# Will this change to a Trainium2 kernel pass its check?

The kernel runs 3 model parts in a row (dcn, ernie, nllbd) on the 8 cores of one Trainium2 chip. It is written with Tile and Bass and kept as a source tree under src/, which a build step joins into one file. The check builds it, runs it in the instruction-level simulator with the race detector on, and compares the outputs with a reference. The source before the change passes.

## The change

~~~diff
--- a/src/common/arena.py
+++ b/src/common/arena.py
@@ -1,29 +1,29 @@
 import math
 from concourse import mybir
 BANKS, BANK_BYTES = 8, 2048
-SBUF_BYTES = 212_000
+SBUF_BYTES = 212_480
 ALIGN = 64
 def size_of(shape, dtype):
     return -(-math.prod(shape[1:]) * mybir.dt.size(dtype) // ALIGN) * ALIGN
-def pack(buffers, order):
-    spans = []
-    for name, shape, dtype, first, last in buffers:
-        spans.append((order.index(first), order.index(last), size_of(shape, dtype), name))
+def pack(buffers, order, beside):
+    at = {stage: (i, i) for i, stage in enumerate(order)}
+    at |= {stage: (at[a][0], at[b][0]) for stage, (a, b) in beside.items()}
+    spans = [(at[first][0], at[last][1], size_of(shape, dtype), name) for name, shape, dtype, first, last in buffers]
     placed, offsets = [], {}
     for a, b, size, name in sorted(spans, key=lambda s: (s[0] - s[1], -s[2])):
-        at = 0
+        place = 0
         for lo, hi in sorted((o, o + n) for x, y, n, o in placed if not (y < a or b < x)):
-            if at + size <= lo:
+            if place + size <= lo:
                 break
-            at = max(at, hi)
-        placed.append((a, b, size, at))
-        offsets[name] = at
-        assert at + size <= SBUF_BYTES, f"SBUF plan: {name} ends at {at + size}"
+            place = max(place, hi)
+        placed.append((a, b, size, place))
+        offsets[name] = place
+        assert place + size <= SBUF_BYTES, f"SBUF plan: {name} ends at {place + size}"
     return offsets
 class Arena:
-    def __init__(self, tc, sbuf, psum, buffers, order):
+    def __init__(self, tc, sbuf, psum, buffers, order, beside):
         self.tc, self.sbuf, self.psum = tc, sbuf, psum
-        self.offsets = pack(buffers, order)
+        self.offsets = pack(buffers, order, beside)
         self.shapes = {b[0]: (b[1], b[2]) for b in buffers}
         self.count = 0
     def sb(self, name):
--- a/src/common/exchange.py
+++ b/src/common/exchange.py
@@ -2,6 +2,8 @@
 from concourse import bass
 from src.common.config import CORES
 from src.common.routes import pair_arms, rank_arms, rank_of, to_partner, to_rank
+IN_FLIGHT = 2
+ARRIVAL = 3000
 def engines(mask):
     return bin(mask).count("1")
 def some(mask, n):
@@ -10,20 +12,30 @@
     return out
 class Exchange:
     def __init__(self, tc, collective):
-        self.tc, self.cc, self.free = tc, collective, list(collective.sems)
+        self.tc, self.cc, self.free, self.reading = tc, collective, list(collective.sems), []
+    def _sent(self, slot, n, sources):
+        self.reading.append((slot, n, sources))
+        if len(self.reading) > IN_FLIGHT:
+            self._settle(1)
+    def _settle(self, count):
+        for slot, n, sources in self.reading[:count]:
+            self.cc.wait_inc(slot, n, acquire_for_writing=sources, block_collective=True)
+        del self.reading[:count]
     def to_partner(self, dst, src):
-        sem, n = self.free.pop(), 0
+        sem, read, n = self.free.pop(), self.free.pop(), 0
         for arm in pair_arms(self.tc):
             to = to_partner(arm)
             n = engines(to.mask)
-            self.cc.remote_dma(dst, src, remote_sem=sem, pid=to.pid, routing_id=to.rid, dma_engine_mask=to.mask)
-        self.cc.wait_inc(sem, n, acquire=[dst])
+            self.cc.remote_dma(dst, src, remote_sem=sem, pid=to.pid, routing_id=to.rid, dma_engine_mask=to.mask, local_sem=read)
+        self._sent(read, n, [src])
+        self.cc.wait_inc(sem, n, acquire=[dst], expected_ns=ARRIVAL)
     def to_all(self, dst, src, pattern):
-        sem = self.free.pop()
-        n = self.cc.remote_dma_broadcast_einops(dst, src, remote_sem=sem, repeat=pattern)
-        self.cc.wait_inc(sem, n, acquire=[dst])
+        sem, read = self.free.pop(), self.free.pop()
+        n = self.cc.remote_dma_broadcast_einops(dst, src, remote_sem=sem, repeat=pattern, local_sem=read)
+        self._sent(read, self.tc.nc.gpsimd.remote_dma_broadcast_local_sem_inc, [src])
+        self.cc.wait_inc(sem, n, acquire=[dst], expected_ns=ARRIVAL)
     def to_ranks(self, pieces_of, targets_of, per, acquire):
-        sem = self.free.pop()
+        sem, read = self.free.pop(), self.free.pop()
         senders = [sum(r in targets_of(s) for s in range(CORES)) for r in range(CORES)]
         for arm in rank_arms(self.tc):
             me, used, transfers = rank_of(arm), 0, []
@@ -32,12 +44,16 @@
                 used |= mask
                 pieces = [([s], [bass.Dst(d, rid=way.rid, pnc=way.pid, write_sem=sem.sem)]) for s, d in pieces_of(me)]
                 transfers.append(bass.RemoteDMATransfer(dma_engine_mask=mask, pieces=pieces))
-            if transfers:
-                self.cc.remote_dma_fused(transfers)
+            self.cc.remote_dma_fused(transfers, local_sem=read)
             if senders[me]:
-                self.cc.wait_inc(sem, senders[me] * per, acquire=acquire)
+                self.cc.wait_inc(sem, senders[me] * per, acquire=acquire, expected_ns=ARRIVAL)
+        self._sent(read, per * len(targets_of(0)), [s for s, _ in pieces_of(0)])
+    def finish(self):
+        self._settle(len(self.reading))
 @contextmanager
 def open_exchange(tc, buffers, n):
     with tc.collective(replica_groups=[list(range(CORES))], shared_outs=[b[:] for b in buffers], sems=n) as cc:
-        yield Exchange(tc, cc)
+        ex = Exchange(tc, cc)
+        yield ex
+        ex.finish()
 
--- a/src/dcn/plan.py
+++ b/src/dcn/plan.py
@@ -16,21 +16,21 @@
     ("dcn.xe", (EXTRA, D), BF, "start", "start"),
     ("dcn.x0", (P, 2 * HT, POS), BF, "start", "dcn.c2"),
     ("dcn.x1", half, BF, "dcn.c0", "dcn.c2"),
-    ("dcn.x2", half, BF, "dcn.c1", "dcn.c2"),
+    ("dcn.x2", half, BF, "dcn.c1", "dcn.d2"),
     ("dcn.x3", half, BF, "dcn.c2", "dcn.d3"),
-    ("dcn.h1", (P, D1_TILES, POS), BF, "dcn.d1a", "dcn.d2"),
-    ("dcn.h2", half, BF, "dcn.d2", "dcn.d3"),
+    ("dcn.h1", (P, D1_TILES, POS), BF, "dcn.d1a", "dcn.d3"),
+    ("dcn.h2", half, BF, "dcn.d2", "ernie.enter"),
     ("dcn.cross0", (P, 2, POS), F32, "dcn.c0", "dcn.c2"),
     ("dcn.cross1", (P, 2, POS), F32, "dcn.c0", "dcn.c2"),
     ("dcn.xc", half, F32, "dcn.c2", "dcn.out"),
     ("dcn.sq", half, BF, "dcn.c2", "dcn.out"),
-    ("dcn.stat", (P, 2, POS), F32, "dcn.c2", "dcn.out"),
+    ("dcn.stat", (P, 2, POS), F32, "dcn.c2", "ernie.enter"),
     ("dcn.work", (P, 4, POS), F32, "dcn.c2", "dcn.out"),
     ("dcn.xn2", half, F32, "dcn.c2", "dcn.out"),
     ("dcn.deep", half, F32, "dcn.d3", "dcn.out"),
     ("dcn.bias", (P, HT), F32, "dcn.d3", "dcn.out"),
     ("dcn.y", half, BF, "dcn.d3", "last"),
-    ("dcn.ynat", (P, 2, HALF), BF, "dcn.out", "dcn.out"),
+    ("dcn.ynat", (P, 2, HALF), BF, "dcn.out", "ernie.qkv"),
 ] + VECTORS.buffers("start", "dcn.out")
 SHARED = [
     ("dcn.x1p", half, BF, "start", "last"),
--- a/src/ernie/plan.py
+++ b/src/ernie/plan.py
@@ -20,17 +20,17 @@
     t = BLOCK * len(PHASES[ph])
     attn, o, mlp, down, out = STAGES[ph]
     return [
-        (f"ernie.mix{ph}", (P, len(PHASES[ph]), HEADS, BLOCK), BF, attn, o),
+        (f"ernie.mix{ph}", (P, len(PHASES[ph]), HEADS, BLOCK), BF, attn, mlp),
         (f"ernie.x2{ph}", (P, HT, t), F32, o, down),
         (f"ernie.sq{ph}", (P, HT, t), BF, o, o),
-        (f"ernie.s{ph}", (P, sent(t)), F32, o, mlp),
+        (f"ernie.s{ph}", (P, sent(t)), F32, o, down),
         (f"ernie.r{ph}", (P, 3, t), F32, mlp, mlp),
         (f"ernie.h{ph}", (P, 2 * HT, t), BF, mlp, mlp),
-        (f"ernie.hid{ph}", (P, HID, t), BF, mlp, down),
-        *((f"ernie.th{ph}{i}", (P, 512), F32, mlp, mlp) for i in range(2)),
-        *((f"ernie.g{ph}{i}", (P, 512), F32, mlp, mlp) for i in range(2)),
+        (f"ernie.hid{ph}", (P, HID, t), BF, mlp, out),
+        *((f"ernie.th{ph}{i}", (P, 432), BF, mlp, mlp) for i in range(2)),
+        *((f"ernie.g{ph}{i}", (P, 432), F32, mlp, mlp) for i in range(2)),
         (f"ernie.y{ph}", (P, HT, t), BF, down, out),
-        (f"ernie.nat{ph}", (96, -(-t // 96), HALF), BF, out, out),
+        (f"ernie.nat{ph}", (96, -(-t // 96), HALF), BF, out, "ernie.attn_b" if ph == "a" else "last"),
     ]
 def shared_of(ph):
     t = BLOCK * len(PHASES[ph])
@@ -47,20 +47,20 @@
     ("ernie.key", (P, QUARTERS, BLOCK), F32, "start", "start"),
     ("ernie.mask", (P, 3, QUARTERS, BLOCK), BF, "start", "ernie.attn_b"),
     ("ernie.one", (1, 1), F32, "start", "ernie.qkv"),
-    ("ernie.sent", (P, sent(TOKENS)), F32, "ernie.enter", "ernie.qkv"),
+    ("ernie.sent", (P, sent(TOKENS)), F32, "ernie.enter", "ernie.o_a"),
     ("ernie.sq", (P, HT, TOKENS), BF, "ernie.enter", "ernie.enter"),
     ("ernie.rstd", (P, 3, TOKENS), F32, "ernie.qkv", "ernie.qkv"),
     ("ernie.rcol", (96, 2), F32, "ernie.qkv", "ernie.qkv"),
     *((f"ernie.qb{i}", (P, 2, TOKENS), BF, "ernie.qkv", "ernie.qkv") for i in range(2)),
     *((f"ernie.t{i}", (P, 2, TOKENS), F32, "ernie.qkv", "ernie.qkv") for i in range(4)),
     ("ernie.q", (P, QUARTERS, HEADS, BLOCK), BF, "ernie.qkv", "ernie.attn_b"),
-    ("ernie.k", (P, TOKENS), BF, "ernie.qkv", "ernie.qkv"),
-    ("ernie.v", (96, 2, E), BF, "ernie.qkv", "ernie.qkv"),
+    ("ernie.k", (P, TOKENS), BF, "ernie.qkv", "ernie.o_a"),
+    ("ernie.v", (96, 2, E), BF, "ernie.qkv", "ernie.o_a"),
     *((f"ernie.p{i}", (P, QUARTERS * 192), BF, *ATTN) for i in range(3)),
     *((f"ernie.pt{i}", (P, 6, HEADS * BLOCK), BF, *ATTN) for i in range(2)),
     *small_buffers("ernie", 3, *ATTN),
     *per_phase("a"), *per_phase("b"),
-    ("ernie.hand", (P, HT, BLOCK // 2), BF, "ernie.out_a", "ernie.out_a"),
+    ("ernie.hand", (P, HT, BLOCK // 2), BF, "ernie.out_a", "ernie.attn_b"),
 ] + VECTORS.buffers("start", "ernie.o_b")
 SHARED = [
     ("ernie.sentp", (P, sent(TOKENS)), F32, "start", "last"),
--- a/src/nllbd/attention.py
+++ b/src/nllbd/attention.py
@@ -51,5 +51,5 @@
     for hd in range(2):
         rows = slice(hd * E, (hd + 1) * E)
         nc.vector.tensor_scalar(out=mix[rows, :], in0=out[rows, hd, :], scalar1=VECTORS.col(st, bias)[rows, :], scalar2=None, op0=ALU.add)
-    st.ex.to_all(st.t[to][:], mix[:], "R p f -> S p R f")
+    st.ex.to_all(st.t[to], mix[:], "R p f -> S p R f")
 
--- a/src/nllbd/ffn.py
+++ b/src/nllbd/ffn.py
@@ -6,7 +6,7 @@
 def out_projection(st, banks, w, mix, to):
     y = st.arena.sb("nllbd.y")
     project(st, banks, st.t[mix], f"nllbd_w_{w}", f"nllbd_b_{w}", y)
-    st.ex.to_all(st.t[to][:], y[:], "R p f -> S p R f")
+    st.ex.to_all(st.t[to], y[:], "R p f -> S p R f")
     residual(st, to)
 def up(st, banks):
     h, w, hid = norm(st, banks, "m"), st.t["nllbd_w_up"], st.arena.sb("nllbd.hid")
@@ -19,7 +19,7 @@
     hid, w, y = st.t["nllbd.hidall"], st.t["nllbd_w_down"], st.arena.sb("nllbd.y")
     linear(st, banks, 1, range(FT * UP), lambda k, n: w[:, k, :], lambda k: hid[:, k // UP, k % UP, :], T,
            lambda n0, ps: st.nc.scalar.activation(out=y[:], in_=ps[:, 0, :], func=ACT.Identity, bias=VECTORS.col(st, "nllbd_b_down")), name="down")
-    st.ex.to_all(st.t["nllbd.y3"][:], y[:], "R p f -> S p R f")
+    st.ex.to_all(st.t["nllbd.y3"], y[:], "R p f -> S p R f")
     residual(st, "nllbd.y3")
 def store(st, banks, out):
     nc, xb, nat = st.nc, st.t["nllbd.xb"], st.arena.sb("nllbd.nat")
--- a/src/nllbd/norm.py
+++ b/src/nllbd/norm.py
@@ -12,7 +12,7 @@
     st.t["nllbd.x"], st.t["nllbd.xb"] = x, xb
 def residual(st, name):
     x, xb = st.t["nllbd.x"], st.arena.sb("nllbd.xb")
-    st.nc.vector.tensor_tensor(out=x[:], in0=x[:], in1=st.t[name][:], op=ALU.add)
+    st.nc.vector.tensor_tensor(out=x[:], in0=x[:], in1=st.t[name], op=ALU.add)
     st.nc.scalar.copy(out=xb[:], in_=x[:])
     st.t["nllbd.xb"] = xb
 def norm(st, banks, which):
--- a/src/nllbd/plan.py
+++ b/src/nllbd/plan.py
@@ -41,8 +41,13 @@
 ] + VECTORS.buffers("start", OUT)
 SHARED = [
     ("nllbd.xin", (P, CORES, HT, BLOCK // 2), BF, "start", "last"),
-    *((f"nllbd.{n}", (P, CORES, T), BF, "start", "last") for n in ("mix1", "y1", "mix2", "y2", "y3")),
     ("nllbd.hidall", (P, CORES, UP, T), BF, "start", "last"),
 ]
+REUSED = {"nllbd.mix1": ("dcn.h1p", 0), "nllbd.y1": ("dcn.h1p", 1), "nllbd.mix2": ("dcn.x1p", 0), "nllbd.y2": ("dcn.x2p", 0), "nllbd.y3": ("dcn.h2p", 0)}
 EXCHANGES = 7
+def reuse(st):
+    n = CORES * T
+    for name, (old, at) in REUSED.items():
+        flat = st.t[old][:].rearrange("p n t -> p (n t)")
+        st.t[name] = flat[:, at * n:(at + 1) * n].rearrange("p (r t) -> p r t", r=CORES)
 
--- a/src/schedule.py
+++ b/src/schedule.py
@@ -17,11 +17,13 @@
 from src.nllbd import norm as nllbd_norm
 from src.nllbd import plan as nllbd
 from src.nllbd.config import VECTORS as NLLBD_VECTORS
-ORDER = ["first", "start", *dcn.STAGES, *ernie.ENTRY, nllbd.MEMORY, *ernie.STAGES["a"], *nllbd.STAGES, *ernie.STAGES["b"], "last"]
+ORDER = ["first", "start", *dcn.STAGES, *ernie.ENTRY, nllbd.MEMORY, *ernie.STAGES["a"], *ernie.STAGES["b"], "last"]
+BESIDE = {stage: (ernie.STAGES["b"][0], ernie.STAGES["b"][-1]) for stage in nllbd.STAGES}
 LOADS = [*dcn.LOADS, *ernie.LOADS, *nllbd.LOADS]
 SHARED = [*dcn.SHARED, *ernie.SHARED, *nllbd.SHARED]
 BUFFERS = [*consts.BUFFERS, *rsqrt.BUFFERS, *dcn.BUFFERS, *ernie.BUFFERS, *nllbd.BUFFERS, *SHARED, *(load.buffer for load in LOADS)]
 EXCHANGES = dcn.EXCHANGES + 1 + ernie.EXCHANGES + nllbd.EXCHANGES
+SLOTS = 2 * EXCHANGES
 def run(st):
     tc, nc = st.tc, st.nc
     st.pid = nc.partition_id()
@@ -29,7 +31,7 @@
     y0 = nc.dram_tensor("y0_staged", [1024, D], BF)[:, :]
     y1 = nc.dram_tensor("y1_staged", [768, D], BF)[:, :]
     with tc.sbuf_pool(name="arena", bufs=1) as sbuf, tc.psum_pool(name="banks", bufs=1) as psum:
-        st.arena = Arena(tc, sbuf, psum, BUFFERS, ORDER)
+        st.arena = Arena(tc, sbuf, psum, BUFFERS, ORDER, BESIDE)
         st.stream = Stream(st, LOADS)
         load.start(st)
         st.stream.issue("start")
@@ -44,7 +46,8 @@
         for name, *_ in SHARED:
             st.t[name] = st.arena.sb(name)
             shared.append(st.t[name])
-        with exchange.open_exchange(tc, [*shared, y0, y1], EXCHANGES) as ex:
+        nllbd.reuse(st)
+        with exchange.open_exchange(tc, [*shared, y0, y1], SLOTS) as ex:
             st.ex = ex
             layer_1(st, y0)
             layer_2(st, y1)
~~~

## Review

The change alters the arena packer, the semaphore use of the exchange, the lifetimes in the plans of dcn and ernie, and the shared buffers of nllbd. What is the layer order in the schedule, and where do the stages of nllbd run against those of ernie b?

~~~text
$ cat -n src/schedule.py | sed -n '74,140p'
74	def layer_2(st, y1):
75	    main, side = Banks(st.arena, range(4)), Banks(st.arena, (4, 5))
76	    st.stream.issue("dcn.out")
77	    memory.start(st)
78	    enter.enter(st, 4)
79	    st.stream.issue("ernie.enter")
80	    qkv.qkv(st, main, side)
81	    memory.memory(st, Banks(st.arena, (6, 7)))
82	    st.stream.issue("ernie.attn_a")
83	    count = [0]
84	    for ph in "ab":
85	        attention.attention(st, ph, count, side)
86	        oproj.oproj(st, main, 4, ph)
87	        mlp.gate_up(st, main, ph, *((6, 12) if ph == "a" else (3, 3)))
88	        mlp.down(st, main, ph)
89	        ernie_out.send_out(st, side, ph, y1)
90	        if ph == "a":
91	            ernie_out.hand_over(st)
92	            layer_3(st)
93	def layer_3(st):
94	    banks = Banks(st.arena, (6, 7))
95	    nllbd_norm.start(st)
96	    nllbd_attention.self_attention(st, banks)
97	    ffn.out_projection(st, banks, "o", "nllbd.mix1", "nllbd.y1")
98	    nllbd_attention.cross_attention(st, banks)
99	    ffn.out_projection(st, banks, "co", "nllbd.mix2", "nllbd.y2")
100	    ffn.up(st, banks)
101	    ffn.down(st, banks)
102	    ffn.store(st, banks, st.outs[2])
~~~

How does the arena allocate a tile: one Tile tile per name at a fixed offset?

~~~text
$ cat -n src/common/arena.py | sed -n '1,80p'
1	import math
2	from concourse import mybir
3	BANKS, BANK_BYTES = 8, 2048
4	SBUF_BYTES = 212_000
5	ALIGN = 64
6	def size_of(shape, dtype):
7	    return -(-math.prod(shape[1:]) * mybir.dt.size(dtype) // ALIGN) * ALIGN
8	def pack(buffers, order):
9	    spans = []
10	    for name, shape, dtype, first, last in buffers:
11	        spans.append((order.index(first), order.index(last), size_of(shape, dtype), name))
12	    placed, offsets = [], {}
13	    for a, b, size, name in sorted(spans, key=lambda s: (s[0] - s[1], -s[2])):
14	        at = 0
15	        for lo, hi in sorted((o, o + n) for x, y, n, o in placed if not (y < a or b < x)):
16	            if at + size <= lo:
17	                break
18	            at = max(at, hi)
19	        placed.append((a, b, size, at))
20	        offsets[name] = at
21	        assert at + size <= SBUF_BYTES, f"SBUF plan: {name} ends at {at + size}"
22	    return offsets
23	class Arena:
24	    def __init__(self, tc, sbuf, psum, buffers, order):
25	        self.tc, self.sbuf, self.psum = tc, sbuf, psum
26	        self.offsets = pack(buffers, order)
27	        self.shapes = {b[0]: (b[1], b[2]) for b in buffers}
28	        self.count = 0
29	    def sb(self, name):
30	        shape, dtype = self.shapes[name]
31	        tag = name.replace(".", "_")
32	        return self.sbuf.tile(list(shape), dtype, name=tag, tag=tag, offset=self.offsets[name])
33	    def ps(self, bank, shape, dtype, name="ps"):
34	        assert math.prod(shape[1:]) * mybir.dt.size(dtype) <= (BANKS - bank) * BANK_BYTES
35	        self.count += 1
36	        tag = f"{name}_{self.count}"
37	        return self.psum.tile(list(shape), dtype, name=tag, tag=tag, offset=bank * BANK_BYTES)
38	class Banks:
39	    def __init__(self, arena, banks):
40	        self.arena, self.banks, self.at = arena, list(banks), 0
41	    def take(self, shape, dtype, name="acc"):
42	        bank = self.banks[self.at % len(self.banks)]
43	        self.at += 1
44	        return self.arena.ps(bank, shape, dtype, name)
~~~

The changed exchange settles a read after two more sends, or at the end of the block. Hazards to close: a source rewritten before its late wait, bytes of dcn tiles reused by nllbd, pack order, and local counts. Which lines send?

~~~text
$ grep -rnE 'ex\.to_(all|ranks|partner)|EXCHANGES|\.free|wait_inc' src
src/ernie/mlp.py:33:            st.ex.to_partner(hidp[:, at, :], hid[:, at, :])
src/ernie/plan.py:71:EXCHANGES = 2 + QUARTERS + 2 + 2 + 4 + 2
src/ernie/enter.py:19:    st.ex.to_partner(st.t["ernie.sentp"][:], sent[:])
src/ernie/attention.py:47:    st.ex.to_partner(st.t[f"ernie.mix{ph}p"][:, at, :, :], mix[:, at, :, :])
src/ernie/qkv.py:68:    st.ex.to_ranks(pieces, lambda rank: [2 * g + rank % 2 for g in range(PAIRS)], 4, acquire=[kall[:], vall[:]])
src/ernie/out.py:20:    st.ex.to_ranks(pieces, lambda rank: [0], 8, acquire=[staged])
src/ernie/out.py:24:    st.ex.to_all(st.t["nllbd.xin"][:], hand[:], "R p n f -> S p R n f")
src/ernie/oproj.py:18:    st.ex.to_partner(st.t[f"ernie.s{ph}p"][:], sent[:])
src/nllbd/plan.py:47:EXCHANGES = 7
src/nllbd/attention.py:54:    st.ex.to_all(st.t[to][:], mix[:], "R p f -> S p R f")
src/nllbd/ffn.py:9:    st.ex.to_all(st.t[to][:], y[:], "R p f -> S p R f")
src/nllbd/ffn.py:17:    st.ex.to_all(st.t["nllbd.hidall"][:], hid[:], "R p n f -> S p R n f")
src/nllbd/ffn.py:22:    st.ex.to_all(st.t["nllbd.y3"][:], y[:], "R p f -> S p R f")
src/schedule.py:24:EXCHANGES = dcn.EXCHANGES + 1 + ernie.EXCHANGES + nllbd.EXCHANGES
src/schedule.py:47:        with exchange.open_exchange(tc, [*shared, y0, y1], EXCHANGES) as ex:
src/dcn/norm.py:17:    st.ex.to_partner(st.t["dcn.statp"][:], stat[:])
src/dcn/cross.py:21:        st.ex.to_partner(st.t[f"dcn.x{i + 1}p"][:], new[:])
src/dcn/plan.py:42:EXCHANGES = 6
src/dcn/deep.py:16:    st.ex.to_partner(st.t["dcn.h1p"][:, n0:n0 + 4, :], h1[:, n0:n0 + 4, :])
src/dcn/deep.py:22:    st.ex.to_partner(st.t["dcn.h2p"][:], h2[:])
src/dcn/out.py:18:    st.ex.to_ranks(pieces, lambda rank: [0], 8, acquire=[staged])
src/common/exchange.py:13:        self.tc, self.cc, self.free = tc, collective, list(collective.sems)
src/common/exchange.py:15:        sem, n = self.free.pop(), 0
src/common/exchange.py:20:        self.cc.wait_inc(sem, n, acquire=[dst])
src/common/exchange.py:22:        sem = self.free.pop()
src/common/exchange.py:24:        self.cc.wait_inc(sem, n, acquire=[dst])
src/common/exchange.py:26:        sem = self.free.pop()
src/common/exchange.py:38:                self.cc.wait_inc(sem, senders[me] * per, acquire=acquire)
~~~

Where does the library define the collective object with its local semaphore argument, the acquire for writing and the flag that blocks the collective?

~~~text
$ grep -rnE 'acquire_for_writing|block_collective|remote_dma_broadcast_local_sem_inc|expected_ns|def remote_dma' lib/concourse
(library or docs, not printed)
~~~

The arena gives each name one tag. How do the nllbd attention functions allocate nllbd.mix and write it before the send?

~~~text
$ cat -n src/nllbd/attention.py | sed -n '1,60p'
1	from concourse import mybir
2	from src.common.config import ACT, ALU, BF, F32, P
3	from src.common.linear import linear
4	from src.common.softmax import BIG, Softmax
5	from src.nllbd.config import E, FT, MEM, SCALE, T, VECTORS
6	from src.nllbd.norm import norm
7	def start(st):
8	    mask = st.t["nllbd.mask"] = st.arena.sb("nllbd.mask")
9	    st.nc.gpsimd.memset(mask[:], 0.0)
10	    st.nc.gpsimd.affine_select(out=mask[:], in_=mask[:], compare_op=ALU.is_ge, fill=BIG, base=0, pattern=[[-1, T]], channel_multiplier=1)
11	def project(st, banks, h, w, bias, out):
12	    linear(st, banks, 1, range(FT), lambda k, n: st.t[w][:, k, :], lambda k: h[:, k, :], T,
13	           lambda n0, ps: st.nc.scalar.activation(out=out[:], in_=ps[:, 0, :], func=ACT.Identity, bias=VECTORS.col(st, bias)), name="proj")
14	def self_attention(st, banks):
15	    nc, sb = st.nc, st.arena.sb
16	    h = norm(st, banks, "a")
17	    q, k, v = sb("nllbd.q"), sb("nllbd.k"), sb("nllbd.v")
18	    project(st, banks, h, "nllbd_w_q", "nllbd_b_q", q)
19	    project(st, banks, h, "nllbd_w_k", "nllbd_b_k", k)
20	    ps = banks.take([T, P], F32, "v")
21	    for i in range(FT):
22	        nc.tensor.matmul(ps[:], lhsT=h[:, i, :], rhs=st.t["nllbd_w_v"][:, i, :], start=i == 0, stop=i == FT - 1)
23	    nc.vector.tensor_copy(out=v[:], in_=ps[:])
24	    attend(st, banks, q, k, lambda m: v[:], T, st.t["nllbd.mask"], "nllbd_b_v", "nllbd.mix1")
25	def cross_attention(st, banks):
26	    h = norm(st, banks, "c")
27	    q = st.arena.sb("nllbd.q")
28	    project(st, banks, h, "nllbd_w_cq", "nllbd_b_cq", q)
29	    cv = st.t["nllbd.cv"]
30	    attend(st, banks, q, st.t["nllbd.ck"], lambda m: cv[:, m, :], MEM, None, "nllbd_b_cv", "nllbd.mix2")
31	def attend(st, banks, q, k, value, keys, mask, bias, to):
32	    nc, sb = st.nc, st.arena.sb
33	    softmax = st.t.setdefault("nllbd.softmax", Softmax(st, "nllbd", 2, SCALE))
34	    probs, pt, mix = sb("nllbd.p"), sb("nllbd.pt"), sb("nllbd.mix")
35	    tiles = -(-keys // P)
36	    width = keys // tiles
37	    for hd in range(2):
38	        rows = slice(hd * E, (hd + 1) * E)
39	        ps = banks.take([T, keys], F32, "s")
40	        if mask is not None:
41	            nc.tensor.matmul(ps[:], lhsT=st.consts.ident[:T, :T], rhs=mask[:], start=True, stop=False)
42	        nc.tensor.matmul(ps[:], lhsT=q[rows, :], rhs=k[rows, :], start=mask is None, stop=True)
43	        diag = softmax(ps[:], (probs[:, hd, :keys], ps[:]), T)
44	        tp = banks.take([P, tiles, T], F32, "pt")
45	        for m in range(tiles):
46	            nc.tensor.matmul(tp[:width, m, :], lhsT=probs[:, hd, m * width:(m + 1) * width], rhs=diag, start=m == 0, stop=True, skip_group_check=True)
47	        nc.vector.tensor_copy(out=pt[:width, :tiles, hd, :], in_=tp[:width, :, :])
48	    out = banks.take([P, 2, T], F32, "av")
49	    for m in range(tiles):
50	        nc.tensor.matmul(out[:], lhsT=value(m), rhs=pt[:width, m, :, :], start=m == 0, stop=m == tiles - 1)
51	    for hd in range(2):
52	        rows = slice(hd * E, (hd + 1) * E)
53	        nc.vector.tensor_scalar(out=mix[rows, :], in0=out[rows, hd, :], scalar1=VECTORS.col(st, bias)[rows, :], scalar2=None, op0=ALU.add)
54	    st.ex.to_all(st.t[to][:], mix[:], "R p f -> S p R f")
~~~

Lines 34 and 53 to 54 allocate, write and send nllbd.mix twice, with one y1 send between, so mix1's wait comes after the second mix is allocated. The grep pointed to lib/concourse/tile.py 607 to 806. What does Tile demand of sources, local semaphores and waits?

~~~text
$ cat -n lib/concourse/tile.py | sed -n '600,679p'
(library or docs, not printed)
~~~

The block of tile.py goes on beyond line 679. How do the slot object and wait_inc use acquire_for_writing, block_collective and expected_ns?

~~~text
$ cat -n lib/concourse/tile.py | sed -n '680,759p'
(library or docs, not printed)
~~~

The same block of tile.py goes on beyond line 759. Does a wait with block_collective hold the queue on Pool?

~~~text
$ cat -n lib/concourse/tile.py | sed -n '760,839p'
(library or docs, not printed)
~~~

Tile tracks nothing about the completion of a send with a local slot: the announced wait is what makes a later writer wait for the source read. A wait for everything sent on the slot has to execute before the next ring reset, and the first send in an If or Switch arm brings one. What kind of arms does routes.py use?

~~~text
$ cat -n src/common/routes.py | sed -n '1,80p'
1	from concourse.libnrt import PhysicalAddress, get_dma_mask_from_physical, logical_to_physical_core_id
2	from src.common.config import CORES, POOL
3	PAIR_ARMS, RANK_ARMS = 128, 256
4	class Route:
5	    def __init__(self, arm, phys):
6	        here = int(arm) % 128
7	        pa = PhysicalAddress.from_phys(phys, node_id=arm.node_id_4)
8	        assert phys // CORES == here // CORES
9	        self.pid, self.rid, self.mask = pa.pnc, pa.rid, get_dma_mask_from_physical(here, phys)
10	def to_partner(arm):
11	    return Route(arm, (int(arm) % 128) ^ 1)
12	def to_rank(arm, rank):
13	    first = arm.logical - arm.logical % CORES
14	    return Route(arm, logical_to_physical_core_id(first + rank, arm.node_id_4, trn_type="TRN2"))
15	def rank_of(arm):
16	    return arm.logical % CORES
17	def pair_arms(tc):
18	    return tc.SwitchCoreId([POOL], n=PAIR_ARMS)
19	def rank_arms(tc):
20	    return tc.SwitchCoreId([POOL], n=RANK_ARMS)
~~~

routes.py line 18 to 20 gives core-id switches, which bring no ring reset of their own. How do out_projection, up and down allocate nllbd.y and nllbd.hid?

~~~text
$ cat -n src/nllbd/ffn.py | sed -n '1,45p'
1	from src.common.config import ACT, BF, P
2	from src.common.linear import linear
3	from src.nllbd.attention import project
4	from src.nllbd.config import FT, T, UP, VECTORS
5	from src.nllbd.norm import norm, residual
6	def out_projection(st, banks, w, mix, to):
7	    y = st.arena.sb("nllbd.y")
8	    project(st, banks, st.t[mix], f"nllbd_w_{w}", f"nllbd_b_{w}", y)
9	    st.ex.to_all(st.t[to][:], y[:], "R p f -> S p R f")
10	    residual(st, to)
11	def up(st, banks):
12	    h, w, hid = norm(st, banks, "m"), st.t["nllbd_w_up"], st.arena.sb("nllbd.hid")
13	    def evacuate(n0, ps):
14	        for j in range(ps.shape[1]):
15	            st.nc.scalar.activation(out=hid[:, n0 + j, :], in_=ps[:, j, :], func=ACT.Relu, bias=VECTORS.col(st, "nllbd_b_up", n0 + j))
16	    linear(st, banks, UP, range(FT), lambda k, n: w[:, k, n * P:(n + 1) * P], lambda k: h[:, k, :], T, evacuate, name="up")
17	    st.ex.to_all(st.t["nllbd.hidall"][:], hid[:], "R p n f -> S p R n f")
18	def down(st, banks):
19	    hid, w, y = st.t["nllbd.hidall"], st.t["nllbd_w_down"], st.arena.sb("nllbd.y")
20	    linear(st, banks, 1, range(FT * UP), lambda k, n: w[:, k, :], lambda k: hid[:, k // UP, k % UP, :], T,
21	           lambda n0, ps: st.nc.scalar.activation(out=y[:], in_=ps[:, 0, :], func=ACT.Identity, bias=VECTORS.col(st, "nllbd_b_down")), name="down")
22	    st.ex.to_all(st.t["nllbd.y3"][:], y[:], "R p f -> S p R f")
23	    residual(st, "nllbd.y3")
24	def store(st, banks, out):
25	    nc, xb, nat = st.nc, st.t["nllbd.xb"], st.arena.sb("nllbd.nat")
26	    ps = banks.take([T, FT * P], BF, "y2")
27	    for k in range(FT):
28	        nc.tensor.transpose(ps[:, k * P:(k + 1) * P], xb[:, k, :], st.consts.ident[:])
29	    nc.scalar.copy(out=nat[:], in_=ps[:])
30	    nc.sync.dma_start(out=out[:, :], in_=nat[:])
~~~

mix is allocated again at attention.py 34 before mix1's late wait, and y likewise at ffn.py 7. Which docs lines tell whether an announced wait counts as a use of the tile?

~~~text
$ grep -rnE 'acquire_for_writing|last use|BassTileRelease|Deadlock detected' docs/trainium-docs/programming-models
(library or docs, not printed)
~~~

The docs grep showed that a release depends on each accessor, and that, in a region that fixes an engine's order, the build stops when the slot that some instruction is to take can be freed by nothing but an instruction written after it for the same engine. 02-tile.md lines 206 and 246 speak of written order and releases. How does the pipeline order an older tile's release before a new tile's first write?

~~~text
$ cat -n docs/trainium-docs/programming-models/02-tile.md | sed -n '200,262p'
(library or docs, not printed)
~~~

The diagram shows a release that depends on each accessor. The open point is how the second allocations of nllbd.mix and nllbd.y meet the late waits: does the build find the cycle?

## Verdict

1. The change gives each send a local slot and waits for its source read after two further sends, as a Pool wait traced after the newest send; the reads still open at the end are settled by finish. Before, Tile itself tracked the send's completion.
2. The sends run hand, mix1, y1, mix2: hand from src/ernie/out.py 24, the others from nllbd (attention.py 54, ffn.py 9). After y1, reading holds mix1 and y1. The wait for mix1 is traced only after the mix2 send.
3. attention.py 34 allocates nllbd.mix again for mix2, on the same offset, and line 53 writes it before that send. The new tile's first write needs the release of the old one, which depends on each accessor, likely including the late wait naming it.
4. The cycle: mix1's wait follows the mix2 send by the issue token on Pool; the send needs the mix2 write; the write needs the old tile's release; the release needs the wait. nllbd.y repeats it: y1's wait is traced after the y2 send. Lifetimes in the plan do not separate two tiles of one name.
5. Closed: core-id switches bring no ring reset of their own (routes.py 18 to 20).
6. Open, weighed lower: the packed total under 212480 bytes, cross-core order on the reused dcn tiles, local counts of the fused send. If the late wait were no accessor, step 3 would likely give no cycle.

Forecast: deadlock.

## The check

~~~text
tile_stack_dcn_ernie_nllbd.py: 34 modules, 1177 lines
E   concourse.bass_interp.DeadlockException: Deadlock detected!
E   Tile nllbd_mix_4002 (needed by I-4035, InstTensorScalarPtr from src/nllbd/attention.py:53) is waiting for a slot of tag 'nllbd_mix' (without tag= or offset=, a tile's tag is its name) of pool 'arena' (bufs=1); all of that tag's slots are held by nllbd_mix_3892.
E   If the tiles on a line above must be live at the same time, raise bufs= for their tag or give some of them another tag.
E   If tiles on the same bytes must be live at the same time, give one of them other bytes, for example with offset= or a larger ring window.
Core 0 deadlocked waiting for tile slot nllbd_mix_4002 (space=SB, bytes=24576, tag=Some("nllbd_mix_arena_102")) in I-4035
(cores stuck: [0]; every core's waits and its program are in check.log)
1 failed
~~~

## Finding the cause

The output fits the cycle and shows one edge of it: nllbd_mix_4002, first written at attention.py 53, waits for the slot held by nllbd_mix_3892. A wait traced ahead of the new send would likely free it. Does src/ fix an engine's order anywhere?

~~~text
$ grep -rnE 'manual_schedule|critical|priority|nc\.gpsimd\.|_settle|_sent' src
src/ernie/tables.py:22:    nc.gpsimd.tensor_copy(out=pairs[:, :, :, :, 1], in_=csn[:])
src/ernie/tables.py:23:    nc.gpsimd.tensor_copy(out=pairs[:, 0, :, :, 0], in_=csn[:, 0, :, :])
src/ernie/tables.py:24:    nc.gpsimd.tensor_scalar(out=pairs[:, 1, :, :, 0], in0=csn[:, 1, :, :], scalar1=-1.0, scalar2=None, op0=ALU.mult)
src/ernie/tables.py:34:        nc.gpsimd.tensor_copy(out=swap[:].rearrange("p (f two) -> p f two", two=2)[:, :, a], in_=st.consts.ident[:].rearrange("p (f two) -> p f two", two=2)[:, :, b])
src/ernie/tables.py:36:    nc.gpsimd.iota(key[:], pattern=[[BLOCK, QUARTERS], [1, BLOCK]], base=0, channel_multiplier=0, allow_small_or_imprecise_dtypes=True)
src/ernie/tables.py:38:        nc.gpsimd.tensor_scalar(out=mask[:, rt, :, :], in0=key[:], scalar1=thr[:, rt:rt + 1], scalar2=BIG, op0=ALU.is_gt, op1=ALU.mult)
src/nllbd/attention.py:9:    st.nc.gpsimd.memset(mask[:], 0.0)
src/nllbd/attention.py:10:    st.nc.gpsimd.affine_select(out=mask[:], in_=mask[:], compare_op=ALU.is_ge, fill=BIG, base=0, pattern=[[-1, T]], channel_multiplier=1)
src/common/exchange.py:16:    def _sent(self, slot, n, sources):
src/common/exchange.py:19:            self._settle(1)
src/common/exchange.py:20:    def _settle(self, count):
src/common/exchange.py:30:        self._sent(read, n, [src])
src/common/exchange.py:35:        self._sent(read, self.tc.nc.gpsimd.remote_dma_broadcast_local_sem_inc, [src])
src/common/exchange.py:50:        self._sent(read, per * len(targets_of(0)), [s for s, _ in pieces_of(0)])
src/common/exchange.py:52:        self._settle(len(self.reading))
~~~

What does check.log name as waiting on the tile nllbd_mix_3892 and its release at the time of the stop?

~~~text
$ grep -rnE 'nllbd_mix_3892|nllbd_mix_4002' check.log
8828:Core 0 deadlocked waiting for tile slot nllbd_mix_4002 (space=SB, bytes=24576, tag=Some("nllbd_mix_arena_102")) in instruction I-4035
14890:E   Tile nllbd_mix_4002 (needed by I-4035, InstTensorScalarPtr from src/nllbd/attention.py:53) is waiting for a slot of tag 'nllbd_mix' (without tag= or offset=, a tile's tag is its name) of pool 'arena' (bufs=1); all of that tag's slots are held by nllbd_mix_3892.
~~~

The grep found no manual_schedule, critical or priority in the lines of src/ it listed, and the lines printed from check.log name mix_4002 as waiting for its slot, without showing which instruction holds the release. Does tracing the settling wait ahead of the new send, instead of behind it, let the build finish?

The message names nllbd_mix_4002, first written at attention.py line 53, which waits for the one slot of tag nllbd_mix held by nllbd_mix_3892. The changed _sent (exchange.py 16 to 19) appends the new read and then settles the oldest. After the y1 send the list holds mix1 and y1; mix1's Pool wait is traced only after the mix2 send. That wait names the old mix tile, so its release likely needs the wait. The issue token keeps the wait behind the mix2 send, the send needs the mix2 write, and the write needs the release. nllbd.y has the same shape: y1's wait stands behind the y2 send, and y2's behind the y3 send. The settle after the send is what the change set off.

~~~diff
--- a/src/common/exchange.py
+++ b/src/common/exchange.py
@@ -13,15 +13,17 @@
 class Exchange:
     def __init__(self, tc, collective):
         self.tc, self.cc, self.free, self.reading = tc, collective, list(collective.sems), []
+    def _make_room(self):
+        if len(self.reading) >= IN_FLIGHT:
+            self._settle(1)
     def _sent(self, slot, n, sources):
         self.reading.append((slot, n, sources))
-        if len(self.reading) > IN_FLIGHT:
-            self._settle(1)
     def _settle(self, count):
         for slot, n, sources in self.reading[:count]:
             self.cc.wait_inc(slot, n, acquire_for_writing=sources, block_collective=True)
         del self.reading[:count]
     def to_partner(self, dst, src):
+        self._make_room()
         sem, read, n = self.free.pop(), self.free.pop(), 0
         for arm in pair_arms(self.tc):
             to = to_partner(arm)
@@ -30,11 +32,13 @@
         self._sent(read, n, [src])
         self.cc.wait_inc(sem, n, acquire=[dst], expected_ns=ARRIVAL)
     def to_all(self, dst, src, pattern):
+        self._make_room()
         sem, read = self.free.pop(), self.free.pop()
         n = self.cc.remote_dma_broadcast_einops(dst, src, remote_sem=sem, repeat=pattern, local_sem=read)
         self._sent(read, self.tc.nc.gpsimd.remote_dma_broadcast_local_sem_inc, [src])
         self.cc.wait_inc(sem, n, acquire=[dst], expected_ns=ARRIVAL)
     def to_ranks(self, pieces_of, targets_of, per, acquire):
+        self._make_room()
         sem, read = self.free.pop(), self.free.pop()
         senders = [sum(r in targets_of(s) for s in range(CORES)) for r in range(CORES)]
         for arm in rank_arms(self.tc):
~~~

The build likely finds an order: mix1's wait now stands ahead of the mix2 send, so the old mix tile can be released before the second one is written, and likewise for y. Two reads stay in flight. The run then likely passes, unless the reused dcn tiles or the local counts bring a further fault.

~~~text
tile_stack_dcn_ernie_nllbd.py: 34 modules, 1181 lines
Relative error of output 0 in the simulator: 3.419e-03
Relative error of output 1 in the simulator: 4.651e-03
Relative error of output 2 in the simulator: 5.881e-03
1 passed
~~~

The fix was run again with one part left out at a time (lines of the changed kernel):
- src/common/exchange.py:16: needed; without it: E   AttributeError: 'common_exchange__Exchange' object has no attribute '_make_room'
- src/common/exchange.py:18: not needed, the check passes without it.
- src/common/exchange.py:25: not needed, the check passes without it.
- src/common/exchange.py:33: needed; without it: E   concourse.bass_interp.DeadlockException: Deadlock detected!
- src/common/exchange.py:38: not needed, the check passes without it.

What is left of the fix, which passes:

~~~diff
--- a/src/common/exchange.py
+++ b/src/common/exchange.py
@@ -13,6 +13,9 @@
 class Exchange:
     def __init__(self, tc, collective):
         self.tc, self.cc, self.free, self.reading = tc, collective, list(collective.sems), []
+    def _make_room(self):
+        if len(self.reading) >= IN_FLIGHT:
+            self._settle(1)
     def _sent(self, slot, n, sources):
         self.reading.append((slot, n, sources))
         if len(self.reading) > IN_FLIGHT:
@@ -30,6 +33,7 @@
         self._sent(read, n, [src])
         self.cc.wait_inc(sem, n, acquire=[dst], expected_ns=ARRIVAL)
     def to_all(self, dst, src, pattern):
+        self._make_room()
         sem, read = self.free.pop(), self.free.pop()
         n = self.cc.remote_dma_broadcast_einops(dst, src, remote_sem=sem, repeat=pattern, local_sem=read)
         self._sent(read, self.tc.nc.gpsimd.remote_dma_broadcast_local_sem_inc, [src])
~~~

## Why

The changed _sent in src/common/exchange.py settles the oldest source read after the newest send is traced. For the second nllbd.mix send, that puts the Pool wait naming the first mix tile behind the send. That send reads the second tile, whose write at src/nllbd/attention.py line 53 waits for the slot the first holds; what keeps that slot is likely the wait, though the message does not say so. Tile's scheduler stopped the build there. With _make_room called at the top of to_all the check passed; the fix without that call deadlocked, its tile unprinted. The call also moves the waits for nllbd.y, which the runs do not isolate.

In these runs, tracing the first mix tile's wait behind the second's send deadlocked and tracing it ahead held; the source before the change had no such wait.

Read before the verdict: src/schedule.py:74-140, src/common/arena.py:1-80, src/nllbd/attention.py:1-60, lib/concourse/tile.py:600-679, lib/concourse/tile.py:680-759, lib/concourse/tile.py:760-839, src/common/routes.py:1-80, src/nllbd/ffn.py:1-45, docs/trainium-docs/programming-models/02-tile.md:200-262.
